# Will this change to a Trainium2 kernel pass its check?

The kernel runs 3 model parts in a row (internlm, longf, tinymoe) on the 8 cores of one Trainium2 chip. It is written with Tile and Bass and kept as a source tree under src/, which a build step joins into one file. The check builds it, runs it in the instruction-level simulator with the race detector on, and compares the outputs with a reference. The source before the change passes.

## The change

~~~diff
--- a/src/common/consts.py
+++ b/src/common/consts.py
@@ -19,6 +19,8 @@
         self.owned = area.take("owned", [P, PAD + ROWS + PAD], BF16, "load-out")
         nc.gpsimd.memset(self.ident[:], 1.0)
         keep(nc, self.ident[:], -1, ALU.is_equal, 0, 1, 0.0)
+        nc.gpsimd.memset(self.owned[:], 0.0)
+        self.spread_owners(self.owned[:, PAD : PAD + ROWS])
         nc.gpsimd.memset(self.upto[:], 0.0)
         keep(nc, self.upto[:], -1, ALU.is_ge, 0, 1, MASKED)
         nc.gpsimd.memset(self.half[:], -0.5)
@@ -26,8 +28,6 @@
         keep(nc, self.eighth[:], -1, ALU.is_equal, 0, 1, 0.0)
     def late(self):
         self.nc.gpsimd.memset(self.one[:], 1.0)
-        self.nc.gpsimd.memset(self.owned[:], 0.0)
-        self.spread_owners(self.owned[:, PAD : PAD + ROWS])
         self.nc.gpsimd.memset(self.since[:], 0.0)
         keep(self.nc, self.since[:], 1, ALU.is_ge, 0, -1, MASKED)
     def spread_owners(self, out):
--- a/src/internlm/attention.py
+++ b/src/internlm/attention.py
@@ -24,11 +24,11 @@
 def weigh(k, plan, i):
     begin_weights(k, plan, i)
     end_weights(k, plan, i)
-def flip_weights(k, plan, i):
+def flip_weights(k, plan, i, engines=("dve", "act")):
     count = i + 1
     turned = plan.weightsT.take()
     turns = k.pairs if count == TILES else k.turns
-    for g, engine in enumerate(("dve", "act")):
+    for g, engine in enumerate(engines):
         bank = turns.take("turn", [P, count, P], BF16)
         flip(k.nc, bank, [plan.weighted[i][g][:, j, :] for j in range(count)], k.consts.ident)
         copy(k.nc, engine, turned[:, :count, g, :], bank[:])
--- a/src/internlm/output.py
+++ b/src/internlm/output.py
@@ -12,14 +12,15 @@
     return plan.y_far[:, i * FAR_COLUMNS : (i + 1) * FAR_COLUMNS]
 def own_first(plan):
     return plan.y_far[:, TILES * FAR_COLUMNS :]
-def project_near(k, link, plan, i):
+def project_near(k, plan, i):
     out = project_columns(k, k.outputs, plan, i, plan.w_near, plan.x_near[:, i, :])
     if i == 0:
         copy(k.nc, "act", own_first(plan), out[:])
         return
-    y = plan.y.take()
-    copy(k.nc, "dve", y[:], out[:])
-    link.gather(plan.y_near[i][:], y[:], "R t c -> S t R c")
+    plan.own[i] = plan.y.take()
+    copy(k.nc, "act" if i == TILES - 1 else "dve", plan.own[i][:], out[:])
+def send_near(link, plan, i):
+    link.gather(plan.y_near[i][:], plan.own[i][:], "R t c -> S t R c")
 def project_far(k, plan, i):
     out = project_columns(k, k.far, plan, i, plan.w_far, plan.x_far[:, i, :])
     copy(k.nc, "act", own_far(plan, i), out[:])
--- a/src/internlm/plan.py
+++ b/src/internlm/plan.py
@@ -46,7 +46,7 @@
         self.weightsT = s.ring("weightsT", [P, TILES, QUERIES, P], BF16, 1, "attn1")
         self.small = s.ring("small", [P, 4, QUERIES], F32, 4, "attn1")
         self.mix = s.ring("mix", [P, QUERIES, P], BF16, 3, "attn1")
-        self.scaled, self.flipped, self.projected, self.heads, self.scored, self.weighted = {}, {}, {}, {}, {}, {}
+        self.scaled, self.flipped, self.projected, self.heads, self.scored, self.weighted, self.own = {}, {}, {}, {}, {}, {}, {}
     def angles_of(self, i):
         part = next(n for n, tiles in enumerate(ANGLE_PARTS) if i in tiles)
         return [t[:, i - ANGLE_PARTS[part][0], :] for t in self.angles[part]]
--- a/src/longf/plan.py
+++ b/src/longf/plan.py
@@ -22,12 +22,13 @@
         self.weightsT = s.ring("weights2T", [P, 3, P], BF16, 4, "attn2-crit2")
         self.small = s.ring("small2", [P, 4, HEADS], F32, 4, "attn2-crit2")
         self.v = s.take("v2", [P, TILES, HEADS * HEAD], BF16, "attn2-crit2")
+        self.qk = s.ring("qk2", [P, 2 * HEADS * HEAD], BF16, 2, "attn2-crit2")
         self.qkT = s.take("qk2T", [P, 2, TOKENS], BF16, "attn2-crit2")
         s = k.area(WORK, WORK_END - 1760)
         self.mix = s.take("mix2", [P, TOKENS], BF16, "attn2-ffn2")
         self.mix_all = s.take("mix2_all", [P, CORES, OWN], BF16, "attn2-ffn2")
         self.near_wide = s.ring("near_wide", [NEAR, WIDTH], BF16, 1, "crit2")
-        self.scored, self.weighted, self.flipped = {}, {}, {}
+        self.scored, self.weighted, self.flipped, self.projected = {}, {}, {}, {}
     def _near(self, k):
         s = k.area(LATE, LATE + 24_576)
         self.xT = s.ring("x2T", [P, STEPS, P], BF16, 2, "attn2-crit2")
--- a/src/longf/qkv.py
+++ b/src/longf/qkv.py
@@ -1,13 +1,26 @@
 from src.common.evac import copy
-from src.common.pe import chain
-from src.common.types import F32, P
-from src.longf.config import HEAD, HEADS, ROW_QKV, ROWS, SCALE, STEPS
+from src.common.pe import chain, flip
+from src.common.types import ALU, BF16, F32, P
+from src.longf.config import HEAD, HEADS, QKV, ROW_QKV, ROWS, SCALE, STEPS
 WIDE = HEADS * HEAD
 QUERY, KEY, VALUE = range(3)
 def columns(which):
     return slice(which * WIDE, (which + 1) * WIDE)
-def project(k, plan, j, *parts):
-    out, ones = k.sums.take("qkv2", [P, len(parts), P], F32), k.consts.row(ROW_QKV, ROWS, P)
+def project(k, plan, j):
+    out = k.sums.take("qkv2", [P, QKV], F32)
+    bias = (k.consts.row(ROW_QKV, ROWS, P), plan.rows[:, 0:QKV])
+    chain(k.nc, out[:], [bias, *((plan.flipped[j][:, s, :], plan.w_qkv[:, s, :]) for s in range(STEPS))])
+    plan.projected[j] = plan.qk.take()
+    copy(k.nc, "act", plan.projected[j][:], out[:, : 2 * WIDE])
+    copy(k.nc, "act", plan.v[:, j, :], out[:, columns(VALUE)])
+def flip_heads(k, plan, j):
+    bank = k.flips.take("flip", [P, 2, P], BF16)
+    flip(k.nc, bank, [plan.projected[j][:, columns(n)] for n in (QUERY, KEY)], k.consts.ident)
+    tokens = slice(j * P, (j + 1) * P)
+    k.nc.vector.tensor_single_scalar(plan.qkT[:, QUERY, tokens], bank[:, QUERY, :], SCALE, ALU.mult)
+    copy(k.nc, "dve", plan.qkT[:, KEY, tokens], bank[:, KEY, :])
+def project_flipped(k, plan, j, *parts):
+    out, ones, tokens = k.sums.take("qkv2", [P, len(parts), P], F32), k.consts.row(ROW_QKV, ROWS, P), slice(j * P, (j + 1) * P)
     for n, which in enumerate(parts):
         bias, w = plan.rows[:, columns(which)], plan.w_qkv[:, :, columns(which)]
         steps = [(plan.flipped[j][:, s, :], w[:, s, :]) for s in range(STEPS)]
@@ -17,7 +30,7 @@
         if which == VALUE:
             copy(k.nc, "act", plan.v[:, j, :], out[:, n, :])
         elif which == KEY:
-            copy(k.nc, "dve", plan.qkT[:, KEY, j * P : (j + 1) * P], out[:, n, :])
+            copy(k.nc, "dve", plan.qkT[:, KEY, tokens], out[:, n, :])
         else:
-            k.nc.scalar.mul(plan.qkT[:, QUERY, j * P : (j + 1) * P], out[:, n, :], SCALE)
+            k.nc.scalar.mul(plan.qkT[:, QUERY, tokens], out[:, n, :], SCALE)
 
--- a/src/schedule.py
+++ b/src/schedule.py
@@ -61,9 +61,10 @@
             "weigh": lambda i: attention1.weigh(k, p, i),
             "begin_weights": lambda i: attention1.begin_weights(k, p, i),
             "end_weights": lambda i: attention1.end_weights(k, p, i),
-            "flip_weights": lambda i: attention1.flip_weights(k, p, i),
+            "flip_weights": lambda i, *engines: attention1.flip_weights(k, p, i, engines or ("dve", "act")),
             "mix": lambda i: attention1.mix_values(k, self.link, p, i),
-            "near_out": lambda i: output1.project_near(k, self.link, p, i),
+            "near_out": lambda i: output1.project_near(k, p, i),
+            "send_near": lambda i: output1.send_near(self.link, p, i),
             "far_out": lambda i: output1.project_far(k, p, i),
             "send_far": lambda: output1.send_far(self.link, p),
             "store_near": lambda *tiles: output1.store_near(k, p, tiles),
@@ -116,7 +117,10 @@
             "flip_rows": lambda: params2.flip_rows(k, p),
             "spread_norm": lambda n: own.spread_norm(k, p, n),
             "flip2": lambda j: tokens2.flip_tokens(k, p, self.one, j),
-            "project2": lambda j, *parts: qkv2.project(k, p, j, *parts or (qkv2.KEY, qkv2.QUERY, qkv2.VALUE)),
+            "project2": lambda j: qkv2.project(k, p, j),
+            "flip_heads2": lambda j: qkv2.flip_heads(k, p, j),
+            "keys2": lambda j: qkv2.project_flipped(k, p, j, qkv2.KEY, qkv2.VALUE),
+            "queries2": lambda j: qkv2.project_flipped(k, p, j, qkv2.QUERY),
             "links": lambda n: (near_links, last_links)[n](),
             "load_heads": lambda: self.load(loads2.head_loads(k, p, self.pool_core)),
             "load_biases": lambda: self.load(loads2.bias_loads(k, p, self.core)),
--- a/src/score.py
+++ b/src/score.py
@@ -19,6 +19,10 @@
 begin_weights = step("begin_weights")
 end_weights = step("end_weights")
 near_out = step("near_out")
+send_near = step("send_near")
+flip_heads2 = step("flip_heads2")
+keys2 = step("keys2")
+queries2 = step("queries2")
 far_out = step("far_out")
 send_far = step("send_far")
 store_near = step("store_near")
@@ -69,17 +73,19 @@
     project(2, 3), turn(2), stats(4), late_consts(),
     project(3, 0), flip_heads(2), flip_weights(1), project(3, 1), mix(1), weigh(2), flip(4), project(3, 2), project(3, 3),
     turn(3), flip_weights(2), project(4, 0), flip_heads(3), mix(2), weigh(3), project(4, 1), project(4, 2), project(4, 3),
-    flip_weights(3), turn(4), mix(3), near_out(1), flip_heads(4), begin_weights(4), near_out(2), end_weights(4), wake(20), near_out(3),
+    flip_weights(3), turn(4), mix(3), near_out(1), send_near(1), flip_heads(4), begin_weights(4), near_out(2), send_near(2), end_weights(4),
+    warm(1), near_out(3), send_near(3),
 )
 CROSSING = (
-    links(0), near_consts(), flip2(0), project2(0), mark(1), load_lift(0, 0, after=1), flip2(1), project2(1), flip2(2), project2(2, 1, 2),
+    links(0), near_consts(), flip2(0), project2(0), flip2(1), flip_heads2(0), project2(1), mark(1), load_lift(0, 0, after=1), flip2(2),
+    flip_heads2(1), keys2(2),
 )
 LONGF = (
-    near_attend(0), flip_weights(4), near_attend(1), near(0), mix(4), near_attend(2), near_attend(3),
-    project2(2, 0), flip_rows(), weigh2(0), mark(2), load_lift(0, 1, after=2), load_lift(1, after=2), near_out(4), wake(8),
-    near(1), far_out(3), near(2), far_out(2), near(3), near(4), wake(8), near(5), near(6),
-    flip2(3), project2(3), load_small(), wake(8),
-    near(7), near(8), mark_sent(3), load_lower(0, after=3), load_lift(2), merge_gains(), weigh2(1), far_out(4), far_out(0), near_out(0),
+    near_attend(0), near_attend(1), near(0), flip_weights(4, "act", "act"), warm(1), near_attend(2), near_attend(3), mix(4),
+    queries2(2), flip_rows(), weigh2(0), mark(2), load_lift(0, 1, after=2), load_lift(1, after=2), warm(1),
+    near(1), near_out(4), far_out(3), near(2), send_near(4), near(3), near(4), wake(8), near(5), near(6),
+    flip2(3), project2(3), load_small(), flip_heads2(3), warm(1),
+    near(7), far_out(2), near(8), mark_sent(3), load_lower(0, after=3), load_lift(2), merge_gains(), weigh2(1), far_out(4), far_out(0), near_out(0),
     load_own(),
 )
 TINYMOE = (
~~~

## Review

The diff draws banks from k.sums, k.flips, k.turns, k.pairs and k.outputs and adds the ring qk2 and the dict plan.own. Where are these pools built, and which code takes a bank from each of them?

~~~text
$ grep -rnE '\b(sums|flips|turns|pairs|outputs)\b' src
src/tinymoe/tokens.py:19:        bank = k.flips.take("flip", [P, SOURCE_STEPS // 2, TOKENS], BF16)
src/tinymoe/tokens.py:27:        gain, bias = norm_of(before, "m", n, pairs=True)
src/tinymoe/tokens.py:32:    total = k.sums.take("squares", [TOKENS, 1], F32)
src/tinymoe/tokens.py:43:    root = k.sums.take("root", [P, TOKENS], F32)
src/tinymoe/tokens.py:46:    factor = k.sums.take("factor", [P, EXPERTS, TOKENS], F32)
src/tinymoe/experts.py:11:def lift(k, plan, x, quarter, sums):
src/tinymoe/experts.py:14:        sums += lift_banks(k, 1)
src/tinymoe/experts.py:15:    lift_matrix(k, plan, (plan.gate, plan.up)[which][x], sums[which], (2 * half, 2 * half + 1))
src/tinymoe/experts.py:16:def gate(k, plan, x, sums):
src/tinymoe/experts.py:20:    nc.vector.tensor_tensor(gated[:], sums[0][:], plan.root[:].unsqueeze(1).to_broadcast(wide), ALU.mult)
src/tinymoe/experts.py:22:    nc.vector.tensor_tensor(lifted[:], sums[1][:], plan.factor[:, x, :].unsqueeze(1).to_broadcast(wide), ALU.mult)
src/tinymoe/experts.py:25:def lower(k, plan, x, hidden, sums):
src/tinymoe/experts.py:27:        for c, bank in enumerate(sums):
src/tinymoe/experts.py:29:    for c, bank in enumerate(sums):
src/tinymoe/output.py:5:def partial(k, plan, sums):
src/tinymoe/output.py:6:    for c, bank in enumerate(sums):
src/tinymoe/pipeline.py:10:    def step(self, k, plan, x, before, sums):
src/tinymoe/pipeline.py:19:            (self.lowered, 1): [plan.down[x - 1], before, *sums, plan.hT],
src/tinymoe/pipeline.py:24:            lower(k, plan, x - 1, before, sums).then_inc(self.lowered, 1)
src/schedule.py:113:            "wake": lambda n: keep_warm(k.nc, k.flips.take("warm", [P, P], F32)[:], k.consts.ident[:], n),
src/schedule.py:136:        sums, hidden = {}, {}
src/schedule.py:139:                experts3.lift(k, p, x, quarter, sums.setdefault(x, []))
src/schedule.py:141:            hidden[x] = experts3.gate(k, p, x, sums[x])
src/schedule.py:144:            hidden[x] = pipeline.step(k, p, x, hidden[x - 1], self.sums)
src/schedule.py:147:                self.sums = experts3.output_banks(k)
src/schedule.py:148:            experts3.lower(k, p, x, hidden[x], self.sums)
src/schedule.py:150:            lambda: (output3.partial(k, p, self.sums), output3.scatter(self.link, p)),
src/internlm/tokens.py:31:        bank = k.flips.take("flip", [P, HALF, P], BF16)
src/internlm/output.py:16:    out = project_columns(k, k.outputs, plan, i, plan.w_near, plan.x_near[:, i, :])
src/internlm/attention.py:8:    ring = k.pairs if i < BANK_TILES else k.wide
src/internlm/attention.py:30:    turns = k.pairs if count == TILES else k.turns
src/internlm/attention.py:32:        bank = turns.take("turn", [P, count, P], BF16)
src/internlm/attention.py:37:    out = (k.sums if i == TILES - 1 else k.mixes).take("mix", [HEAD, QUERIES, P], F32)
src/internlm/qkv.py:23:    pairs, straight, crossed, out = (t.rearrange("t h (two e) -> t h two e", two=2) for t in (raw[:], part[:, 0], part[:, 1], qk[:]))
src/internlm/qkv.py:27:    nc.vector.tensor_tensor(straight, pairs, cos, ALU.mult)
src/internlm/qkv.py:29:        nc.vector.tensor_tensor(crossed[:, :, half, :], pairs[:, :, 1 - half, :], sin, ALU.mult)
src/internlm/qkv.py:34:    bank = k.flips.take("flip", [P, TURNED, P], BF16)
src/common/first.py:10:def send(tc, handle, sem, pairs):
src/common/first.py:14:            handle.wait_entry_barrier(synchronizes=[landing(0) for landing, _ in pairs])
src/common/first.py:17:        for landing, src in pairs:
(81 lines in all)
~~~

The grep showed users of the banks, among them the wake step at schedule.py line 113, and not the construction of the pools, since it was cut at 40 of 81 lines. The diff calls near_attend and a step warm that its hunks do not define, and links, whose near_links they do not show; what do the lines of schedule.py around the changed hunks do for each, and where does k come from?

~~~text
$ cat -n src/schedule.py | sed -n '1,80p'
1	from contextlib import ExitStack
2	from src import score
3	from src.common.exchange import exchange
4	from src.common.pe import keep_warm
5	from src.common.program import Program
6	from src.common.types import ENGINE, F32, P
7	from src.internlm import attention as attention1
8	from src.internlm import loads as loads1
9	from src.internlm import output as output1
10	from src.internlm import qkv as qkv1
11	from src.internlm import tokens as tokens1
12	from src.internlm.config import STEPS as STEPS1
13	from src.internlm.config import TILES as TILES1
14	from src.internlm.plan import Plan as Plan1
15	from src.longf import attention as attention2
16	from src.longf import loads as loads2
17	from src.longf import near, own
18	from src.longf import params as params2
19	from src.longf import qkv as qkv2
20	from src.longf import tokens as tokens2
21	from src.longf.plan import Plan as Plan2
22	from src.tinymoe import experts as experts3
23	from src.tinymoe import loads as loads3
24	from src.tinymoe import output as output3
25	from src.tinymoe import tokens as tokens3
26	from src.tinymoe.pipeline import Pipeline
27	from src.tinymoe.plan import Plan as Plan3
28	QUARTER = STEPS1 // 4
29	LATER_SENDS = 13
30	class Schedule:
31	    def __init__(self, k):
32	        self.k = k
33	        self.one, self.two, self.three = Plan1(k), Plan2(k), Plan3(k)
34	        self.links = ExitStack()
35	        self.link = self.mark = None
36	        self.steps = self.internlm() | self.longf() | self.tinymoe()
37	    def connect(self, outs, sends, stream=None, spare=0):
38	        self.links.close()
39	        self.link = self.links.enter_context(exchange(self.k.tc, outs, sends, stream, spare))
40	    def play(self, steps):
41	        for step in steps:
42	            self.mark = step.after
43	            self.steps[step.name](*step.numbers)
44	    def load(self, loads):
45	        self.k.stream.load(loads, self.mark)
46	    def begin(self):
47	        self.load(loads1.first_loads(self.k, self.one))
48	        self.core, self.pool_core = self.k.nc.sync.partition_id(), self.k.nc.gpsimd.partition_id()
49	        self.connect([t[:] for t in self.one.mix_all[:-1] + [self.one.y_near[i] for i in (1, 2, 3)]], 2 * TILES1 - 3, spare=LATER_SENDS)
50	    def internlm(self):
51	        k, p = self.k, self.one
52	        return {
53	            "load_w_o": lambda: self.load(loads1.output_loads(k, p, self.pool_core)),
54	            "stats": lambda i: tokens1.statistics(k, p, i, self.pool_core),
55	            "flip": lambda i: tokens1.flip_tokens(k, p, i),
56	            "spread_gain": lambda: tokens1.spread_gain(k, p),
57	            "scale": lambda i: tokens1.scale_tokens(k, p, i),
58	            "project": lambda i, q: qkv1.project(k, p, i, range(q * QUARTER, (q + 1) * QUARTER)),
59	            "turn": lambda i: qkv1.turn_heads(k, p, i),
60	            "flip_heads": lambda i: qkv1.flip_heads(k, p, i),
61	            "weigh": lambda i: attention1.weigh(k, p, i),
62	            "begin_weights": lambda i: attention1.begin_weights(k, p, i),
63	            "end_weights": lambda i: attention1.end_weights(k, p, i),
64	            "flip_weights": lambda i: attention1.flip_weights(k, p, i),
65	            "mix": lambda i: attention1.mix_values(k, self.link, p, i),
66	            "near_out": lambda i: output1.project_near(k, self.link, p, i),
67	            "far_out": lambda i: output1.project_far(k, p, i),
68	            "send_far": lambda: output1.send_far(self.link, p),
69	            "store_near": lambda *tiles: output1.store_near(k, p, tiles),
70	            "store_far": lambda: output1.store_far(k, self.link, p),
71	        }
72	    def longf(self):
73	        k, p = self.k, self.two
74	        def near_links():
75	            arrivals = (p.near_mix_all, p.near_parts, p.near_out_rows, self.one.mix_all[-1], self.one.y_near[4])
76	            self.connect([t[:] for t in arrivals], 5, "near")
77	        def last_links():
78	            arrivals = (p.mix_all, p.midT_all, *p.parts, self.three.parts, self.three.y_all)
79	            self.connect([*(t[:] for t in arrivals), self.one.far[:, :, :]], 8, "last")
80	        group = attention2.near_group()
~~~

Lines 31 and 32 show k as an argument of Schedule, and lines 38 and 74 to 76 that near_links closes the earlier exchange and sets 5 sends over five arrivals, but warm lies outside the printed lines. The diff hunks of score.py reorder near_attend(1) and flip_weights(4), add warm steps and leave links(0) first in CROSSING; what is the order of steps before the change, and is warm defined there?

~~~text
$ cat -n src/score.py | sed -n '1,80p'
1	from typing import NamedTuple
2	class Step(NamedTuple):
3	    name: str
4	    numbers: tuple
5	    after: int | None
6	def step(name):
7	    return lambda *numbers, after=None: Step(name, numbers, after)
8	stats = step("stats")
9	flip = step("flip")
10	spread_gain = step("spread_gain")
11	scale = step("scale")
12	load_w_o = step("load_w_o")
13	project = step("project")
14	turn = step("turn")
15	flip_heads = step("flip_heads")
16	weigh = step("weigh")
17	flip_weights = step("flip_weights")
18	mix = step("mix")
19	begin_weights = step("begin_weights")
20	end_weights = step("end_weights")
21	near_out = step("near_out")
22	far_out = step("far_out")
23	send_far = step("send_far")
24	store_near = step("store_near")
25	store_far = step("store_far")
26	late_consts = step("late_consts")
27	near_consts = step("near_consts")
28	flip2 = step("flip2")
29	project2 = step("project2")
30	links = step("links")
31	load_own = step("load_own")
32	weigh2 = step("weigh2")
33	flip_weights2 = step("flip_weights2")
34	mix2 = step("mix2")
35	near_attend = step("near_attend")
36	near = step("near")
37	own = step("own")
38	own_lift = step("own_lift")
39	own_lower = step("own_lower")
40	spread_norm = step("spread_norm")
41	mark = step("mark")
42	mark_sent = step("mark_sent")
43	hold_sends = step("hold_sends")
44	wake = step("wake")
45	warm = step("warm")
46	load_heads = step("load_heads")
47	load_biases = step("load_biases")
48	load_rows = step("load_rows")
49	load_small = step("load_small")
50	flip_rows = step("flip_rows")
51	scales = step("scales")
52	merge_gains = step("merge_gains")
53	keep3 = step("keep3")
54	flip3 = step("flip3")
55	factors = step("factors")
56	lift = step("lift")
57	gate = step("gate")
58	lower = step("lower")
59	expert = step("expert")
60	finish = step("finish")
61	load_lift = step("load_lift")
62	load_lower = step("load_lower")
63	INTERNLM = (
64	    spread_gain(), wake(20), scale(0), flip(0), stats(0), load_biases(), load_rows(),
65	    project(0, 0), project(0, 1), scale(1), flip(1), stats(1), scale(2), project(0, 2), project(0, 3), turn(0), load_w_o(), stats(2),
66	    load_heads(), project(1, 0), project(1, 1), flip(2), project(1, 2), scale(3), flip_heads(0), weigh(0), project(1, 3),
67	    turn(1), stats(3),
68	    project(2, 0), project(2, 1), flip_heads(1), flip_weights(0), flip(3), weigh(1), mix(0), project(2, 2), scale(4),
69	    project(2, 3), turn(2), stats(4), late_consts(),
70	    project(3, 0), flip_heads(2), flip_weights(1), project(3, 1), mix(1), weigh(2), flip(4), project(3, 2), project(3, 3),
71	    turn(3), flip_weights(2), project(4, 0), flip_heads(3), mix(2), weigh(3), project(4, 1), project(4, 2), project(4, 3),
72	    flip_weights(3), turn(4), mix(3), near_out(1), flip_heads(4), begin_weights(4), near_out(2), end_weights(4), wake(20), near_out(3),
73	)
74	CROSSING = (
75	    links(0), near_consts(), flip2(0), project2(0), mark(1), load_lift(0, 0, after=1), flip2(1), project2(1), flip2(2), project2(2, 1, 2),
76	)
77	LONGF = (
78	    near_attend(0), flip_weights(4), near_attend(1), near(0), mix(4), near_attend(2), near_attend(3),
79	    project2(2, 0), flip_rows(), weigh2(0), mark(2), load_lift(0, 1, after=2), load_lift(1, after=2), near_out(4), wake(8),
80	    near(1), far_out(3), near(2), far_out(2), near(3), near(4), wake(8), near(5), near(6),
~~~

Schedule.py line 5 imports Program from src/common/program.py, which is likely the source of k. The diff draws qkv2 banks from k.sums at the width QKV, flips from k.flips and turns from k.turns; which banks does each pool hold?

~~~text
$ cat -n src/common/program.py | sed -n '1,60p'
1	from src.common.arena import END, SMALL, Area, Arena, Banks
2	from src.common.consts import Consts
3	from src.common.order import Marks
4	from src.common.stream import Stream
5	CONSTANTS_END = SMALL + 1312
6	class Program:
7	    def __init__(self, tc, ins, outs, stack):
8	        self.tc, self.nc, self.ins, self.outs = tc, tc.nc, ins, outs
9	        self.arena = Arena(tc, stack)
10	        self.consts = Consts(self.nc, Area(self.arena, SMALL, CONSTANTS_END))
11	        self.marks = Marks(tc)
12	        self.stream = Stream(tc, self.marks)
13	        self.flips = Banks(self.arena, [0, 1])
14	        self.spread = Banks(self.arena, [2, 3, 4, 5])
15	        self.pairs = Banks(self.arena, [2, 3])
16	        self.wide = Banks(self.arena, [2, 3, 4, 5], width=2)
17	        self.turns = Banks(self.arena, [5, 4])
18	        self.mixes = Banks(self.arena, [5])
19	        self.heads = Banks(self.arena, [6, 7])
20	        self.outputs = Banks(self.arena, [7])
21	        self.far = Banks(self.arena, [6, 7])
22	        self.near = Banks(self.arena, [2, 3])
23	        self.scores = Banks(self.arena, [4, 5, 0, 1, 4, 5, 4, 5, 4, 5])
24	        self.sums = Banks(self.arena, [6, 7])
25	        self.lifts = Banks(self.arena, [2, 3, 4, 5])
26	        self.lone = Banks(self.arena, [0])
27	        self.own = Banks(self.arena, [0, 4, 5])
28	    def area(self, start=CONSTANTS_END, end=END):
29	        return Area(self.arena, start, end)
~~~

Program.py lines 13 to 27 show flips on banks 0 and 1, pairs and near both on 2 and 3, scores on 4, 5, 0 and 1, turns on 5 and 4, sums, heads and far on 6 and 7, and outputs on 7; sizes are not shown there. Line 1 names Arena, Area and Banks in src/common/arena.py; how is a bank released to its next taker, and what does a phase such as attn2-crit2 guarantee?

~~~text
$ cat -n src/common/arena.py | sed -n '1,80p'
1	from math import prod
2	from src.common.types import BYTES
3	SLOT = 36_864
4	A, B, C, D = (n * SLOT for n in range(4))
5	SMALL = 4 * SLOT
6	END = 212_800
7	BANK = 2048
8	PHASES = ("load", "attn1", "proj1", "attn2", "crit2", "ffn2", "moe", "moe2", "out")
9	def size_of(shape, dtype):
10	    return -(-prod(shape[1:]) * BYTES[dtype] // 32) * 32
11	class Arena:
12	    def __init__(self, tc, stack):
13	        self.pool = stack.enter_context(tc.sbuf_pool(name="arena", bufs=1))
14	        self.banks = stack.enter_context(tc.psum_pool(name="banks", bufs=1))
15	        self.spots = []
16	        self.count = 0
17	    def fresh(self, name):
18	        self.count += 1
19	        return f"{name}_{self.count}"
20	    def claim(self, name, at, size, life):
21	        first, last = (PHASES.index(x) for x in (life.split("-") * 2)[:2])
22	        assert at % 32 == 0 and at + size <= END, (name, at, size)
23	        for other, lo, hi, since, until in self.spots:
24	            clash = at < hi and lo < at + size and first <= until and since <= last
25	            assert not clash, f"{name} and {other} share bytes"
26	        self.spots.append((name, at, at + size, first, last))
27	    def put(self, name, shape, dtype, at):
28	        label = self.fresh(name)
29	        return self.pool.tile(list(shape), dtype, name=label, tag=label, offset=at)
30	    def sbuf(self, name, shape, dtype, at, life):
31	        self.claim(name, at, size_of(shape, dtype), life)
32	        return self.put(name, shape, dtype, at)
33	    def psum(self, name, shape, dtype, bank):
34	        assert bank + -(-prod(shape[1:]) * BYTES[dtype] // BANK) <= 8, name
35	        label = self.fresh(name)
36	        return self.banks.tile(list(shape), dtype, name=label, tag=label, offset=bank * BANK)
37	class Area:
38	    def __init__(self, arena, start, end):
39	        self.arena, self.at, self.end = arena, start, end
40	    def _room(self, name, shape, dtype, count=1):
41	        at = self.at
42	        self.at += size_of(shape, dtype) * count
43	        assert self.at <= self.end, f"{name} ends at {self.at}, past {self.end}"
44	        return at
45	    def take(self, name, shape, dtype, life):
46	        return self.arena.sbuf(name, shape, dtype, self._room(name, shape, dtype), life)
47	    def ring(self, name, shape, dtype, count, life):
48	        return Ring(self.arena, name, shape, dtype, self._room(name, shape, dtype, count), count, life)
49	class Banks:
50	    def __init__(self, arena, banks, width=1):
51	        self.arena, self.places, self.turn = arena, banks[::width], 0
52	    def take(self, name, shape, dtype):
53	        bank = self.places[self.turn % len(self.places)]
54	        self.turn += 1
55	        return self.arena.psum(name, shape, dtype, bank)
56	class Ring:
57	    def __init__(self, arena, name, shape, dtype, at, count, life):
58	        self.arena, self.name, self.shape, self.dtype, self.at, self.count, self.turn = arena, name, list(shape), dtype, at, count, 0
59	        self.size = size_of(shape, dtype)
60	        arena.claim(name, at, self.size * count, life)
61	    def take(self):
62	        at = self.at + self.size * (self.turn % self.count)
63	        self.turn += 1
64	        return self.arena.put(self.name, self.shape, self.dtype, at)
~~~

Arena.py lines 49 to 64 show each pool counts turns by itself and each take makes a new tile at a fixed offset. Hazards: near(0) against flip_weights(4) on banks 2 and 3, the qk2 bytes, the banks of warm, owned written earlier, and the order of sends. Schedule.py line 80 stops at near_group; what do near, near_attend, warm and the mark steps run?

~~~text
$ cat -n src/schedule.py | sed -n '80,135p'
80	        group = attention2.near_group()
81	        tile = attention2.tile_group
82	        near_steps = (
83	            lambda: near.begin_projection(k, p, self.one),
84	            lambda: near.end_projection(k, p),
85	            lambda: near.norm_mid(k, p),
86	            lambda: near.flip_mid(k, p),
87	            lambda: near.lift(k, p),
88	            lambda: near.begin_lower(k, p),
89	            lambda: near.lower(k, self.link, p),
90	            lambda: near.sum_parts(k, p),
91	            lambda: near.norm_sums(k, self.link, p),
92	        )
93	        near_attention = (
94	            lambda: attention2.score_heads(k, p, group),
95	            lambda: attention2.soften(k, p, group),
96	            lambda: attention2.flip_weights(k, p, group),
97	            lambda: (attention2.mix_values(k, p, group, p.near_mix[:]), attention2.gather_near(self.link, p)),
98	        )
99	        own_steps = (
100	            lambda: attention2.scatter_own(self.link, p),
101	            lambda: own.project(k, p),
102	            lambda: own.gather_mid(k, self.link, p),
103	            lambda: own.scatter_parts(self.link, p, 0),
104	            lambda: own.scatter_parts(self.link, p, 1),
105	            lambda: own.finish(k, p),
106	            lambda: own.send(self.link, p),
107	        )
108	        return {
109	            "mark": lambda n: k.marks.pass_by(k.nc.tensor, n),
110	            "mark_sent": lambda n: k.marks.pass_by(k.nc.gpsimd, n),
111	            "hold_sends": lambda n: k.marks.hold_sends(n),
112	            "late_consts": lambda: k.consts.late(),
113	            "wake": lambda n: keep_warm(k.nc, k.flips.take("warm", [P, P], F32)[:], k.consts.ident[:], n),
114	            "warm": lambda n, bank=0: keep_warm(k.nc, k.arena.psum("warm", [P, 512], F32, bank)[:], p.w_o[:, 0, 0:512], 2 * n),
115	            "near_consts": lambda: near.constants(k, p),
116	            "flip_rows": lambda: params2.flip_rows(k, p),
117	            "spread_norm": lambda n: own.spread_norm(k, p, n),
118	            "flip2": lambda j: tokens2.flip_tokens(k, p, self.one, j),
119	            "project2": lambda j, *parts: qkv2.project(k, p, j, *parts or (qkv2.KEY, qkv2.QUERY, qkv2.VALUE)),
120	            "links": lambda n: (near_links, last_links)[n](),
121	            "load_heads": lambda: self.load(loads2.head_loads(k, p, self.pool_core)),
122	            "load_biases": lambda: self.load(loads2.bias_loads(k, p, self.core)),
123	            "load_rows": lambda: self.load(loads2.row_loads(k, p)),
124	            "load_own": lambda: loads2.load_own_rows(k, p, self.one),
125	            "weigh2": lambda j: attention2.weigh(k, p, tile(j)),
126	            "flip_weights2": lambda j: attention2.flip_weights(k, p, tile(j)),
127	            "mix2": lambda j: attention2.mix_values(k, p, tile(j), attention2.owned(p, j)),
128	            "near_attend": lambda n: near_attention[n](),
129	            "near": lambda n: near_steps[n](),
130	            "own": lambda n: own_steps[n](),
131	            "own_lift": lambda f: own.lift(k, p, f),
132	            "own_lower": lambda j: [own.lower(k, p, j, h) for h in range(2)],
133	        }
134	    def tinymoe(self):
135	        k, p = self.k, self.three
~~~

Schedule.py lines 82 to 84 answer that near(0) is near.begin_projection and near(1) is near.end_projection, and line 114 shows warm reads columns 0 to 512 of w_o of Plan2 into bank 0. In src/longf/near.py, which bank does begin_projection take and keep, and what is read from it after flip_weights(4)?

~~~text
$ cat -n src/longf/near.py | sed -n '1,75p'
1	from src.common import rows
2	from src.common.consts import MASKED, keep
3	from src.common.evac import copy
4	from src.common.norms import row_stats, scale_and_shift, standardize
5	from src.common.pe import chain, cut, flip
6	from src.common.types import ALU, BF16, F32, FN, P
7	from src.longf.config import EPS, HALF, HIDDEN_STEPS, NEAR, NEAR_OWN, ROW_DOWN, ROW_O, ROWS, STEPS, WIDTH, WINDOW, WORKERS
8	from src.longf.params import norm_of
9	from src.longf.tokens import rows_of
10	HALVES = (slice(0, HALF), slice(HALF, WIDTH))
11	def constants(k, plan):
12	    nc = k.nc
13	    for n, pick in enumerate(plan.picks):
14	        nc.gpsimd.memset(pick[:], 1.0)
15	        keep(nc, pick[:], -2, ALU.is_equal, n * P - 1, 1, 0.0)
16	    nc.gpsimd.memset(plan.near_mask[:], 0.0)
17	    keep(nc, plan.near_mask[:], 1, ALU.is_ge, WINDOW - 1, -2, MASKED)
18	    keep(nc, plan.near_mask[:], -1, ALU.is_ge, WINDOW + 1, 2, MASKED)
19	    k.consts.spread_owners(plan.near_owners[:])
20	def half_tiles(k, name, count=NEAR):
21	    return [k.near.take(name, [count, HALF], F32) for _ in range(2)]
22	def wide_chain(k, out, pairs, start, stop, halves=(0, 1)):
23	    for h in halves:
24	        chain(k.nc, out[h][:], [(lhsT, rhs[:, HALVES[h]]) for lhsT, rhs in pairs], start=start, stop=stop)
25	def begin_projection(k, plan, before):
26	    out = plan.near_out = half_tiles(k, "near_out")
27	    bias = (k.consts.row(ROW_O, ROWS, NEAR), plan.rows[:])
28	    wide_chain(k, out, [bias, *((pick[:], rows_of(before, n)) for n, pick in enumerate(plan.picks))], True, False)
29	def end_projection(k, plan):
30	    wide_chain(k, plan.near_out, [(plan.near_mix_all[:, r, :], plan.w_o[:, r, :]) for r in range(WORKERS)], False, True)
31	def norm_rows(k, plan, out, sums):
32	    count, halves = out.shape[0], [t[:] for t in sums]
33	    scratch = plan.scratch.take()[:count]
34	    row_stats(k.nc, scratch[:, 12:14], halves, scratch[:, 0:12])
35	    standardize(k.nc, [out[:, half] for half in HALVES], halves, scratch[:, 12:14], EPS, scratch[:, 14:17], k.consts.half[:count, :])
36	def norm_mid(k, plan):
37	    plan.near_mid = plan.near_wide.take()
38	    norm_rows(k, plan, plan.near_mid[:], plan.near_out)
39	def flip_mid(k, plan):
40	    for h, engine in enumerate(("act", "dve")):
41	        bank = k.flips.take("flip", [P, STEPS // 2, NEAR], BF16)
42	        flip(k.nc, bank, cut(plan.near_mid[:, HALVES[h]]), k.consts.ident)
43	        for n in range(STEPS // 2):
44	            s = h * STEPS // 2 + n
45	            gain, bias = norm_of(plan, "a", s)
46	            scale_and_shift(k.nc, engine, plan.near_midT[:, s, :], bank[:, n, :], gain, bias)
47	def lift(k, plan):
48	    bank = k.sums.take("near_hidden", [P, HIDDEN_STEPS, NEAR], F32)
49	    ones = k.consts.ident[0:HIDDEN_STEPS, 0:HIDDEN_STEPS].unsqueeze(2).to_broadcast([HIDDEN_STEPS, HIDDEN_STEPS, NEAR])
50	    k.nc.tensor.matmul(bank[:], lhsT=plan.b_up[:], rhs=ones, start=True, stop=False)
51	    for f in range(HIDDEN_STEPS):
52	        pairs = [(plan.w_up[:, s, f * P : (f + 1) * P], plan.near_midT[:, s, :]) for s in range(STEPS)]
53	        chain(k.nc, bank[:, f, :], pairs, start=False, stop=f == HIDDEN_STEPS - 1)
54	    k.nc.scalar.activation(plan.near_hidden[:], bank[:], FN.Gelu_apprx_tanh)
55	def begin_lower(k, plan):
56	    out = plan.near_down = half_tiles(k, "near_down")
57	    wide_chain(k, out, [(k.consts.row(ROW_DOWN, ROWS, NEAR, k.consts.eighth), plan.rows[:])], True, False)
58	    for s in range(STEPS):
59	        h, n = divmod(s, STEPS // 2)
60	        chain(k.nc, out[h][:, n * P : (n + 1) * P], [(plan.near_midT[:, s, :], k.consts.eighth[:])], start=False, stop=False)
61	def lower(k, link, plan):
62	    pairs = [(plan.near_hidden[:, f, :], plan.w_down[:, f, :]) for f in range(HIDDEN_STEPS)]
63	    part = plan.near_wide.take()
64	    for h, engine in enumerate(("act", "dve")):
65	        wide_chain(k, plan.near_down, pairs, False, True, [h])
66	        copy(k.nc, engine, part[:, HALVES[h]], plan.near_down[h][:])
67	    rows.scatter(link, plan.near_parts[:], part[:])
68	def sum_parts(k, plan):
69	    plan.near_sums = half_tiles(k, "near_sum", NEAR_OWN)
70	    wide_chain(k, plan.near_sums, [(plan.near_owners[:], plan.near_parts[:])], True, True)
71	def norm_sums(k, link, plan):
72	    norm_rows(k, plan, plan.near_rows[:], plan.near_sums)
73	    rows.gather(link, plan.near_out_rows[:], plan.near_rows[:])
~~~

Near.py lines 20 to 30 answer that near(0) takes two tiles of banks 2 and 3, starts a chain without stop and leaves it for near(1); attention.py line 30 gives flip_weights(4) k.pairs, also 2 and 3, if TILES is 5. In lib/concourse, what does Tile do when a new tile takes bytes of an older tile that is still read or written later?

~~~text
$ grep -rnE '(overlap|released|stale|deadlock|Deadlock|use.after|evict)' lib/concourse
(library or docs, not printed)
~~~

The library grep did not show what Tile does when a new tile takes bytes of an older live one. In docs, is there a statement on a tile placed at an explicit offset over a tile whose accesses are not finished?

~~~text
$ grep -rnE '(overlapping|same offset|offset=|release(d)? (of|when|after|at)|last (use|access|read)|use.after.release|DeadlockException)' docs
(library or docs, not printed)
~~~

The docs grep pointed to 02-tile.md lines 48 to 65, where the first paragraph on tile offsets has a first write wait for earlier tiles on the same bytes. What does that section say of an older tile that is accessed after a newer tile has taken its bytes: a build-time deadlock, or a run on wrong bytes?

~~~text
$ cat -n docs/trainium-docs/programming-models/02-tile.md | sed -n '46,68p'
(library or docs, not printed)
~~~

The section answers that the first write of a newer tile waits for the last use of older tiles on its bytes. A cycle here could run through the tensor engine, if flip_weights(4) stays ahead of near(1) there. Does src fix the engine order by hand, what is TILES, and where is w_o of warm placed?

~~~text
$ grep -rnE '(manual_schedule|TileContext|schedule=|priority|^TILES|BANK_TILES =|\.w_o\b|\bTILES, .*=)' src
src/schedule.py:114:            "warm": lambda n, bank=0: keep_warm(k.nc, k.arena.psum("warm", [P, 512], F32, bank)[:], p.w_o[:, 0, 0:512], 2 * n),
src/schedule.py:175:    with tc.manual_schedule():
src/internlm/config.py:3:TILES = TOKENS // 128
src/internlm/attention.py:6:BANK_TILES = 4
src/common/consts.py:4:TILES = 4
src/longf/config.py:3:TILES = TOKENS // 128
src/longf/near.py:30:    wide_chain(k, plan.near_out, [(plan.near_mix_all[:, r, :], plan.w_o[:, r, :]) for r in range(WORKERS)], False, True)
src/longf/plan.py:10:        self.w_o = s.take("w2_o", [P, STEPS, WIDTH], BF16, "load-ffn2")
src/longf/own.py:27:    pairs = [(k.consts.row(ROW_O, ROWS, OWN), plan.rows[:]), *((plan.mix_all[:, r, :], plan.w_o[:, r, :]) for r in range(WORKERS))]
src/longf/own.py:50:    out = plan.hidden[:, f, :].rearrange("p (j r t) -> p r j t", j=TILES, r=CORES)
src/longf/own.py:51:    tokens = bank[:].rearrange("p (r j t) -> p r j t", j=TILES, r=CORES)
src/longf/own.py:79:    tiles = k.outs[1][:, :].rearrange("(j r t) (h c) -> h j t r c", j=TILES, t=ROWS_A_TILE, h=2)
~~~

The grep answers that schedule.py line 175 enters tc.manual_schedule and plan.py line 10 gives w_o the life load-ffn2; TILES is TOKENS // 128 in src/internlm/config.py line 3. The remaining doubt of the bank clash is whether TOKENS makes TILES 5, so that attention.py line 30 picks k.pairs for flip_weights(4). What is TOKENS?

~~~text
$ grep -rnE 'TOKENS\b.*=|^TOKENS|manual_schedule|\.play\(' src
src/tinymoe/config.py:1:TOKENS = 96
src/schedule.py:175:    with tc.manual_schedule():
src/schedule.py:179:            s.play(steps)
src/internlm/config.py:1:TOKENS = 640
src/longf/config.py:1:TOKENS = 512
~~~

TOKENS is 640 in src/internlm/config.py, so TILES is 640 // 128 = 5, i = 4 gives count 5, and attention.py line 30 picks k.pairs, banks 2 and 3, for flip_weights(4). The steps are played inside the manual schedule of schedule.py lines 175 to 179. Does the check confirm a cycle of waits between flip_weights(4) and near(1)?

## Verdict

1. The change moves near(0) ahead of flip_weights(4); near(1) stays after it.
2. near(0) is begin_projection (schedule.py 83). near.py 20-28 takes two near_out tiles from k.near, banks 2 and 3 (program.py 22), and starts chains with stop False. near(1), near.py 30, finishes them, and norm_mid, line 38, reads them.
3. flip_weights(4) has count 5; TILES is 640 // 128 = 5, so attention.py 30 picks k.pairs, banks 2 and 3 (program.py 15). Its two turn tiles lie on both near_out banks.
4. Before, flip_weights(4) stood ahead of near(0), so near_out waited for copies already issued. Separate turn counters (arena.py 49-55) give no guard.
5. Now the first turn write must wait for the last use of near_out (02-tile.md 48), which stands behind flip_weights(4) in the order played under manual_schedule (schedule.py 175-179). The matmuls of near(1) likely follow the flips on the tensor engine, so each waits for the other. This weighs most: the build likely stops with a deadlock.
6. Open, not read to the end: the bytes of qk2 (arena.py 23-25 would assert on a clash); the load of w_o, life load-ffn2, against the new warm steps; the earlier memset of owned; the order of send_near(4) against the other sends; the banks of project2 and flip_heads2. None removes the cycle.

Forecast: deadlock.

## The check

~~~text
tile_stack_internlm_longf_tinymoe.py: 40 modules, 1550 lines
E   concourse.bass_interp.DeadlockException: Deadlock detected!
E   Tile turn_236_1211 (needed by I-1212, InstMatmult from src/common/pe.py:10) is waiting for a slot of tag 'turn_236' (without tag= or offset=, a tile's tag is its name) of pool 'banks' (bufs=1); live tiles on the bytes of that tag's free slots: near_out_233_1202.
E   If tiles on the same bytes must be live at the same time, give one of them other bytes, for example with offset= or a larger ring window.
Core 0 deadlocked waiting for tile slot turn_236_1211 (space=PSUM, bytes=262144, tag=Some("turn_236_banks_100")) in I-1212
(cores stuck: [0]; every core's waits and its program are in check.log)
1 failed
~~~

## Finding the cause

The check confirms the cycle: the turn tile of flip_weights(4) waits for near_out, which near(1) and near(2) still use. A likely cure is to set flip_weights(4) ahead of near(0), between near_attend(1) and near(0). Where do the tensor-engine steps of near_attend(0) to near_attend(2) in longf/attention.py, named by schedule.py lines 94 to 97, take banks?

~~~text
$ cat -n src/longf/attention.py | sed -n '1,80p'
1	from dataclasses import dataclass
2	from src.common.evac import copy
3	from src.common.pe import chain, flip
4	from src.common.softmax import softmax
5	from src.common.types import BF16, CORES, F32, P
6	from src.longf.config import HEAD, HEADS, NEAR, NEAR_TILES, TILES
7	@dataclass(frozen=True)
8	class Group:
9	    queries: slice
10	    count: int
11	    keys: range
12	def near_group():
13	    return Group(slice(1, 2 * NEAR, 2), NEAR, range(NEAR_TILES))
14	def tile_group(j):
15	    return Group(slice(j * P, (j + 1) * P), P, range(max(0, j - 1), min(TILES, j + 2)))
16	def masks(k, plan, group):
17	    if group.count == NEAR:
18	        return [(0, plan.near_mask)]
19	    own = group.queries.start // P
20	    return [(n * P, k.consts.since if key < own else k.consts.upto) for n, key in enumerate(group.keys) if key != own]
21	def score(k, plan, group, h):
22	    width = len(group.keys) * P
23	    out = k.scores.take("score2", [group.count, width], F32)
24	    mine = slice(h * HEAD, (h + 1) * HEAD)
25	    keys = plan.qkT[mine, 1, group.keys[0] * P : (group.keys[-1] + 1) * P]
26	    for n, (at, mask) in enumerate(masks(k, plan, group)):
27	        lhsT = k.consts.ident[: group.count, : group.count]
28	        k.nc.tensor.matmul(out[:, at : at + mask.shape[-1]], lhsT=lhsT, rhs=mask[:], start=n == 0, stop=False, skip_group_check=True)
29	    k.nc.tensor.matmul(out[:], lhsT=plan.qkT[mine, 0, group.queries], rhs=keys, start=False, stop=True, skip_group_check=True)
30	    return out
31	def score_heads(k, plan, group):
32	    plan.scored[group] = [score(k, plan, group, h)[:] for h in range(HEADS)]
33	def soften(k, plan, group):
34	    tiles = plan.weighted[group] = [plan.weights.take() for _ in range(HEADS)]
35	    flat = [t[: group.count].rearrange("t j r -> t (j r)")[:, : len(group.keys) * P] for t in tiles]
36	    softmax(k.nc, flat, plan.scored[group], 1.0, plan.small.take()[: group.count])
37	def weigh(k, plan, group):
38	    score_heads(k, plan, group)
39	    soften(k, plan, group)
40	def flip_weights(k, plan, group):
41	    turned = []
42	    for h, engine in enumerate(("dve", "act")):
43	        bank = k.flips.take("flip", [P, len(group.keys), group.count], BF16)
44	        weights = plan.weighted[group][h]
45	        flip(k.nc, bank, [weights[: group.count, n, :] for n in range(len(group.keys))], k.consts.ident)
46	        turned.append(plan.weightsT.take())
47	        copy(k.nc, engine, turned[h][:, : len(group.keys), : group.count], bank[:])
48	    plan.weighted[group] = turned
49	def mix_values(k, plan, group, out):
50	    sums = k.sums.take("mix2", [P, group.count], F32)
51	    for h in range(HEADS):
52	        turned = plan.weighted[group][h]
53	        pairs = [(plan.v[:, key, h * HEAD : (h + 1) * HEAD], turned[:, n, : group.count]) for n, key in enumerate(group.keys)]
54	        chain(k.nc, sums[h * HEAD : (h + 1) * HEAD, :], pairs)
55	    copy(k.nc, "act", out, sums[:] if group.count == NEAR else sums[:].rearrange("e (s t) -> e s t", s=CORES))
56	def owned(plan, j):
57	    return plan.mix[:].rearrange("e (s j t) -> e s j t", s=CORES, j=TILES)[:, :, j, :]
58	def gather_near(link, plan):
59	    link.gather(plan.near_mix_all[:], plan.near_mix[:], "R e t -> S e R t")
60	def scatter_own(link, plan):
61	    link.scatter(plan.mix_all[:], plan.mix[:], "R e (S t) -> S e R t")
~~~

Longf/attention.py lines 23 and 43 answer that near_attend(0) to near_attend(2) take scores and flips banks, 4, 5, 0 and 1, so none of banks 2 and 3; near_attend(3) gathers at line 59. The change also lets that gather run before the one of mix(4). In src/common/exchange.py, named at schedule.py line 3, does the order of sends matter to the arrivals or their waits?

~~~text
$ cat -n src/common/exchange.py | sed -n '1,80p'
1	from contextlib import contextmanager
2	from src.common import first
3	from src.common.types import CHIP
4	class Exchange:
5	    def __init__(self, tc, handle, spare):
6	        self.tc, self.handle, self.used = tc, handle, spare
7	    def _send(self, out, src, **pattern):
8	        sem = self.handle.sems[self.used]
9	        self.used += 1
10	        got = self.handle.remote_dma_broadcast_einops(out, src, remote_sem=sem, **pattern)
11	        self.handle.wait_inc(sem, got, acquire=[out])
12	    def to_first(self, wholes, pairs):
13	        sem = self.handle.sems[self.used]
14	        self.used += 1
15	        return sem, first.send(self.tc, self.handle, sem, pairs), wholes
16	    def collect(self, received, store, *queues):
17	        first.collect(self.tc, self.handle, received, store, *queues)
18	    def gather(self, out, src, pattern, **sizes):
19	        self._send(out, src, repeat=pattern, sizes=sizes)
20	    def scatter(self, out, src, pattern, **sizes):
21	        self._send(out, src, rearrange=pattern, sizes=sizes)
22	@contextmanager
23	def exchange(tc, outs, sends, stream=None, spare=0):
24	    with tc.collective(replica_groups=CHIP, shared_outs=outs, sems=sends + spare, stream=stream) as handle:
25	        yield Exchange(tc, handle, spare)
~~~

Exchange.py lines 8 to 11 answer that each send takes a semaphore of its own and declares its arrivals on it with wait_inc, so a new order of sends gives no shared count. The patch would move flip_weights(4) inside one line of src/score.py. What is the exact text of that line now, and which lines hold the other warm steps?

~~~text
$ grep -rnE 'near_attend\(|warm\(|near\(0\)' src/score.py
77:    warm(1), near_out(3), send_near(3),
84:    near_attend(0), near_attend(1), near(0), flip_weights(4, "act", "act"), warm(1), near_attend(2), near_attend(3), mix(4),
85:    queries2(2), flip_rows(), weigh2(0), mark(2), load_lift(0, 1, after=2), load_lift(1, after=2), warm(1),
87:    flip2(3), project2(3), load_small(), flip_heads2(3), warm(1),
~~~

Line 84 holds flip_weights(4) after near(0), in one place. In that line near_attend(1), whose soften writes weights2 tiles, now precedes flip_weights(4), which reads weights of Plan1. Do the areas of src/longf/plan.py lay weights, small, qk2 or mix over tiles of life attn1 that flip_weights(4) and mix(4) still use?

~~~text
$ cat -n src/longf/plan.py | sed -n '1,60p'
1	from src.common.arena import D
2	from src.common.memory import BIASES, EARLY, GATHERED, LATE, PARTS, WEIGHTS2, WORK, WORK_END, X_OWN, Y_ALL
3	from src.common.types import BF16, CORES, F32, P
4	from src.longf.config import HALF, HEAD, HEADS, HIDDEN_STEPS, NEAR, NEAR_OWN, NEAR_TILES, OWN, QKV, ROWS, STEPS, TILES, TOKENS, WIDTH
5	class Plan:
6	    def __init__(self, k):
7	        a = k.arena
8	        s = k.area(WEIGHTS2, X_OWN)
9	        self.w_qkv = s.take("w2_qkv", [P, STEPS, QKV], BF16, "load-attn2")
10	        self.w_o = s.take("w2_o", [P, STEPS, WIDTH], BF16, "load-ffn2")
11	        self.w_up = s.take("w2_up", [P, STEPS, HIDDEN_STEPS * P], BF16, "load-ffn2")
12	        self.w_down = s.take("w2_down", [P, HIDDEN_STEPS, WIDTH], BF16, "load-ffn2")
13	        s = k.area(BIASES, WORK)
14	        self.rows = s.take("rows", [ROWS, WIDTH], BF16, "load-ffn2")
15	        self.b_up = s.take("b_up", [HIDDEN_STEPS, P], BF16, "load-ffn2")
16	        self._attention(k)
17	        self._near(k)
18	        self._own(k)
19	    def _attention(self, k):
20	        s = k.area(EARLY, LATE)
21	        self.weights = s.ring("weights2", [P, 3, P], BF16, 4, "attn2-crit2")
22	        self.weightsT = s.ring("weights2T", [P, 3, P], BF16, 4, "attn2-crit2")
23	        self.small = s.ring("small2", [P, 4, HEADS], F32, 4, "attn2-crit2")
24	        self.v = s.take("v2", [P, TILES, HEADS * HEAD], BF16, "attn2-crit2")
25	        self.qk = s.ring("qk2", [P, 2 * HEADS * HEAD], BF16, 2, "attn2-crit2")
26	        self.qkT = s.take("qk2T", [P, 2, TOKENS], BF16, "attn2-crit2")
27	        s = k.area(WORK, WORK_END - 1760)
28	        self.mix = s.take("mix2", [P, TOKENS], BF16, "attn2-ffn2")
29	        self.mix_all = s.take("mix2_all", [P, CORES, OWN], BF16, "attn2-ffn2")
30	        self.near_wide = s.ring("near_wide", [NEAR, WIDTH], BF16, 1, "crit2")
31	        self.scored, self.weighted, self.flipped, self.projected = {}, {}, {}, {}
32	    def _near(self, k):
33	        s = k.area(LATE, LATE + 24_576)
34	        self.xT = s.ring("x2T", [P, STEPS, P], BF16, 2, "attn2-crit2")
35	        self.near_mix = s.take("near_mix", [P, NEAR], BF16, "attn2-crit2")
36	        self.near_mix_all = s.take("near_mix_all", [P, CORES, NEAR], BF16, "attn2-crit2")
37	        self.near_mask = s.take("near_mask", [NEAR, NEAR_TILES * P], BF16, "attn2-crit2")
38	        self.picks = [s.take("pick", [P, NEAR], BF16, "attn2-crit2") for _ in range(2)]
39	        self.near_hidden = s.take("near_hidden", [P, HIDDEN_STEPS, NEAR], BF16, "crit2")
40	        self.near_midT = s.take("near_midT", [P, STEPS, NEAR], BF16, "crit2")
41	        self.near_parts = s.take("near_parts", [NEAR, WIDTH], BF16, "attn2-crit2")
42	        self.near_rows = s.take("near_rows", [NEAR_OWN, WIDTH], BF16, "crit2")
43	        self.near_out_rows = s.take("near_out_rows", [NEAR, WIDTH], BF16, "attn2-crit2")
44	        s = k.area(D + 1536, D + 3520)
45	        self.near_owners = s.take("near_owners", [NEAR, NEAR_OWN], BF16, "attn2-out")
46	        self.norms = s.take("norms", [P, 2, HALF], BF16, "attn2-ffn2")
47	        self.params = s.take("params", [P, 2 * STEPS + 1, 8], F32, "attn2-ffn2")
48	        s = k.area(WORK_END - 1760, WORK_END)
49	        self.scratch = s.ring("scratch2", [P, 24], F32, 2, "crit2-ffn2")
50	    def _own(self, k):
51	        s = k.area(X_OWN, Y_ALL)
52	        self.midT = s.take("mid2T", [P, STEPS, OWN], BF16, "ffn2")
53	        s = k.area(WEIGHTS2, WEIGHTS2 + 4608)
54	        self.hidden = s.take("hidden2", [P, HIDDEN_STEPS, TOKENS], BF16, "ffn2-out")
55	        self.wide = s.take("wide2", [P, HALF], BF16, "ffn2-out")
56	        self.y = s.take("y2", [P, HALF], BF16, "ffn2-out")
57	        s = k.area(WEIGHTS2 + 4608, WEIGHTS2 + 13_824)
58	        self.part = s.take("part2", [P, TILES, WIDTH], BF16, "moe")
59	        s = k.area(GATHERED + 12_288, GATHERED + 20_480)
60	        self.midT_all = s.take("mid2T_all", [P, CORES, STEPS, OWN], BF16, "attn2-ffn2")
~~~

The areas of Plan2 and their byte ranges must be set against those of Plan1, whose file src/internlm/plan.py the diff names. Where do weights, weightsT, mix and y of Plan1 lie, and until which phase is each of them claimed?

~~~text
$ cat -n src/internlm/plan.py | sed -n '1,60p'
1	from src.common.arena import A, B, C, D, Ring
2	from src.common.memory import GATHERED, WORK, WORK_END, X_OWN, Y_ALL
3	from src.common.types import BF16, CORES, F32, P
4	from src.internlm.config import ANGLE_PARTS, CHUNKS, FAR_COLUMNS, HEAD, NEAR_COLUMNS, PACK, QUERIES, STEPS, TILES, TURNED, WEIGHTS, WIDTH
5	class Plan:
6	    def __init__(self, k):
7	        a = k.arena
8	        tiles = range(TILES)
9	        self.x = [a.sbuf("x", [P, WIDTH], BF16, C + 4096 * i, "load-attn1") for i in tiles]
10	        size, at, self.w = STEPS // CHUNKS, C + 20_480, []
11	        for c in range(CHUNKS):
12	            self.w.append([])
13	            for name, width in WEIGHTS:
14	                self.w[c].append(a.sbuf(name, [P, size, width], BF16, at, "load-attn1"))
15	                at += size * width * 2
16	        self.xT = Ring(a, "xT", [P, STEPS, P], BF16, D, 2, "attn1")
17	        self.mix_all = [a.sbuf("mix_all", [P, CORES, QUERIES, P], BF16, GATHERED + 4096 * i, "load-proj1") for i in tiles]
18	        s = k.area(D + 28_672, D + 36_864)
19	        self.w_near = s.take("w_near", [P, CORES, QUERIES, NEAR_COLUMNS], BF16, "load-proj1")
20	        self.w_far = s.take("w_far", [P, CORES, QUERIES, FAR_COLUMNS], BF16, "load-proj1")
21	        self.y = Ring(a, "y", [P, NEAR_COLUMNS], BF16, B + 24_576, 3, "proj1-attn2")
22	        s = k.area(X_OWN, Y_ALL)
23	        self.x_near = s.take("x_near", [P, TILES, NEAR_COLUMNS], BF16, "load-proj1")
24	        self.x_far = s.take("x_far", [P, TILES, FAR_COLUMNS], BF16, "load-proj1")
25	        self.y_near = {
26	            i: a.sbuf("y_near", [P, CORES, NEAR_COLUMNS], BF16, Y_ALL + 1536 * (i - 1), "load-attn2") for i in tiles if i
27	        }
28	        self.y_far = a.sbuf("y_far", [P, PACK], BF16, Y_ALL + 6144, "load-attn2")
29	        self.far = k.nc.dram_tensor("far", [CORES, P, PACK], BF16)
30	        self.junk = Ring(a, "junk", [P, WIDTH], BF16, A + 24_576, 1, "load-attn1")
31	        self.xg = Ring(a, "xg", [P, WIDTH], BF16, A + 28_672, 2, "load-attn1")
32	        self.gain = a.sbuf("gain", [P, WIDTH], BF16, B + 25_600, "load-attn1")
33	        self.gain_row = a.sbuf("gain_row", [1, WIDTH], BF16, B + 29_696, "load")
34	        s = k.area(WORK, WORK_END)
35	        self.angles = [
36	            [s.take(name, [P, len(part), HEAD // 2], BF16, "load-attn1") for name in ("cos", "sin")] for part in ANGLE_PARTS
37	        ]
38	        self.root = s.take("root", [P, TILES], F32, "load-attn1")
39	        self.mean_square = s.take("mean_square", [P, TILES], F32, "load-attn1")
40	        self.raw = s.ring("raw", [P, TURNED, HEAD], BF16, 1, "attn1")
41	        self.qk = s.ring("qk", [P, TURNED, HEAD], BF16, 1, "attn1")
42	        self.part = s.ring("part", [P, 2, TURNED, HEAD], BF16, 1, "attn1")
43	        self.qkT = s.take("qkT", [P, TILES, TURNED, P], BF16, "attn1")
44	        self.v = s.take("v", [P, TILES, HEAD], BF16, "attn1")
45	        self.weights = s.ring("weights", [P, TILES, P], BF16, 2, "attn1")
46	        self.weightsT = s.ring("weightsT", [P, TILES, QUERIES, P], BF16, 1, "attn1")
47	        self.small = s.ring("small", [P, 4, QUERIES], F32, 4, "attn1")
48	        self.mix = s.ring("mix", [P, QUERIES, P], BF16, 3, "attn1")
49	        self.scaled, self.flipped, self.projected, self.heads, self.scored, self.weighted, self.own = {}, {}, {}, {}, {}, {}, {}
50	    def angles_of(self, i):
51	        part = next(n for n, tiles in enumerate(ANGLE_PARTS) if i in tiles)
52	        return [t[:, i - ANGLE_PARTS[part][0], :] for t in self.angles[part]]
~~~

Plan.py lines 20 to 26 answer that weights2, weights2T, small2, v2, qk2 and qk2T lie in EARLY to LATE, and internlm/plan.py lines 34 to 48 that weights, weightsT and mix of Plan1 lie in WORK to WORK_END; the numeric addresses are not in those lines. Do the names in src/common/memory.py place EARLY to LATE + 24576 apart from WORK to WORK_END?

~~~text
$ grep -rnE = src/common/memory.py
3:WEIGHTS2 = CONSTANTS_END
4:X_OWN = WEIGHTS2 + 23_040
5:Y_ALL = X_OWN + 2560
6:PARTS = Y_ALL + 8192
7:BIASES = PARTS + 6144 + 1024
8:WORK = BIASES + 1792
9:WORK_END = END
10:EARLY = C
11:LATE = C + 12_288
12:GATHERED = D + 8192
~~~

The lines of memory.py answer yes for the source layout: EARLY is C and LATE + 24576 is C + 36864, which is D by arena.py line 4, below SMALL and therefore below WORK. The near attention tiles thus share no bytes with the weights of Plan1. The cycle is left in banks 2 and 3; does flip_weights(4) ahead of near(0) let the check pass?

The message names turn_236, needed by a matmul of src/common/pe.py line 10, with near_out_233 live on its bytes. Line 84 of src/score.py, as the change writes it, plays near(0) before flip_weights(4). In near.py lines 20 to 28, near(0) takes near_out on banks 2 and 3 and leaves the chains open; near(1) closes them at line 30 and norm_mid reads them at line 38. flip_weights(4) has count 5, equal to TILES, so it takes its turn tiles from k.pairs, the same banks 2 and 3. The turn tile waits for the last use of near_out, which comes later in the order fixed by manual_schedule. With flip_weights(4) first, near(0) takes the banks after its copies.

~~~diff
--- a/src/score.py
+++ b/src/score.py
@@ -81,7 +81,7 @@
     flip_heads2(1), keys2(2),
 )
 LONGF = (
-    near_attend(0), near_attend(1), near(0), flip_weights(4, "act", "act"), warm(1), near_attend(2), near_attend(3), mix(4),
+    near_attend(0), near_attend(1), flip_weights(4, "act", "act"), near(0), warm(1), near_attend(2), near_attend(3), mix(4),
     queries2(2), flip_rows(), weigh2(0), mark(2), load_lift(0, 1, after=2), load_lift(1, after=2), warm(1),
     near(1), near_out(4), far_out(3), near(2), send_near(4), near(3), near(4), wake(8), near(5), near(6),
     flip2(3), project2(3), load_small(), flip_heads2(3), warm(1),
~~~

The build likely gets past turn_236, because near_out now takes banks 2 and 3 after the two turn tiles have been copied out. The check likely passes; the least certain part is the rest of the change, whose values and order have not been run.

~~~text
tile_stack_internlm_longf_tinymoe.py: 40 modules, 1550 lines
Relative error of output 0 in the simulator: 3.708e-03
Relative error of output 1 in the simulator: 6.815e-03
Relative error of output 2 in the simulator: 7.680e-03
1 passed
~~~

## Why

The changed src/score.py played near(0), then flip_weights(4), then near(1). In src/longf/near.py, near(0) takes two near_out tiles from k.near and leaves their chains open; near(1) closes them and norm_mid reads them. With TILES at 5, flip_weights(4) takes its turn tiles from k.pairs, and src/common/program.py puts both pools on banks 2 and 3. So a turn tile waited for a near_out whose remaining uses stood later in the order played under manual_schedule. The build stopped with turn_236_1211 waiting and near_out_233_1202 live on its bytes. Moving only flip_weights(4) ahead of near(0) made the check pass.

In these runs, flip_weights(4) played between near(0) and near(1) deadlocked the build; the source before the change and the last version, both with flip_weights(4) before near(0), passed.

Read before the verdict: src/schedule.py:1-80, src/score.py:1-80, src/common/program.py:1-60, src/common/arena.py:1-80, src/schedule.py:80-135, src/longf/near.py:1-75, docs/trainium-docs/programming-models/02-tile.md:46-68.
